# Will this change to a Trainium2 kernel pass its check?

The kernel runs 3 model parts in a row (whispd, granmoe, helium) on the 8 cores of one Trainium2 chip. It is written with Tile and Bass and kept as a source tree under src/, which a build step joins into one file. The check builds it, runs it in the instruction-level simulator with the race detector on, and compares the outputs with a reference. The source before the change passes.

## The change

~~~diff
--- a/src/schedule.py
+++ b/src/schedule.py
@@ -37,31 +37,38 @@
     norms.normalize(k)
     cross_kv.turned(k, 0, index)
     cross_kv.lifted(k, 0)
-    for i in range(cross_kv.OWN):
-        if i + 1 < cross_kv.OWN:
-            cross_kv.turned(k, i + 1, index)
-            cross_kv.lifted(k, i + 1)
-        cross_kv.products(k, i, index)
+    for i in range(4):
+        cross_kv.turned(k, i + 1, index)
+        cross_kv.lifted(k, i + 1)
+        cross_kv.product_keys(k, i, index)
+        cross_kv.product_values(k, i, index)
         cross_kv.copies(k, i)
         if i == 2:
             norms.turn_in(k)
-        if i == 4:
+        if i == 3:
             wait(k, k.pe, ("vec.qkv", 48), ("ln_a.hi", 3))
             qkv.seed(k)
             biases.emit(k, 1)
-        if i in (3, 5):
-            cross_kv.piece(k, i // 4)
+    cross_kv.piece(k, 0)
     qkv.emit(k, index)
     self_attn.scores(k)
+    cross_kv.product_keys(k, 4, index)
     self_attn.maxima(k)
     self_attn.shift(k)
+    cross_kv.product_values(k, 4, index)
     self_attn.mix(k)
+    cross_kv.turned(k, 5, index)
     self_attn.turned(k)
     out_proj.gather(k, "heads", t.mix_t, t.mix_all, ("self.dve", 7))
+    cross_kv.lifted(k, 5)
+    cross_kv.copies(k, 4)
+    cross_kv.product_keys(k, 5, index)
+    cross_kv.product_values(k, 5, index)
+    cross_kv.copies(k, 5)
+    cross_kv.piece(k, 1)
     out_proj.seed_x(k, index)
     norms.other_gains(k)
     cross_q.seed(k)
-    warm.spin(k, 14)
     out_proj.project(k, "heads", index, "wo", 2, t.mix_all)
     norms.before_cross(k)
     cross_q.emit(k, index)
--- a/src/whispd/cross_kv.py
+++ b/src/whispd/cross_kv.py
@@ -17,16 +17,19 @@
     t = k.t
     wait(k, k.act, ("kv.turned", i + 1), ("kv.pv", max(i - 1, 0)))
     k.act.copy(out=t.mem_t[:, i % 2], in_=k.pb[7][:, 0:768].rearrange("p (c r) -> p c r", c=6)).then_inc(k.sem("kv.mem_t"), 1)
-def products(k, i, index):
+def product_keys(k, i, index):
     t, ps, mem_t = k.t, k.ps[5 + i % 2], k.t.mem_t[:, i % 2]
     if i == 0:
         need(k, k.pe, index, "wck.0")
-        need(k, k.pe, index, "wcv.0")
         wait(k, k.pe, ("bias.dve", 3))
     wait(k, k.pe, ("kv.keys", max(2 * i - 2, 0)), ("kv.mem_t", i + 1))
     for n, (out, cols) in enumerate(pair_and_third(ps, 128)):
         last = chain(k.pe, out, [(t.wck[:, c, cols], mem_t[:, c, :]) for c in range(6)], opens=n == 0)
     last.then_inc(k.sem("kv.pk"), 1)
+def product_values(k, i, index):
+    t, mem_t = k.t, k.t.mem_t[:, i % 2]
+    if i == 0:
+        need(k, k.pe, index, "wcv.0")
     wait(k, k.pe, ("kv.vals", max(i - 1, 0)))
     chain(k.pe, k.ps[i % 2][:, 0:192], [(mem_t[:, c, :], t.wcv[:, c, :]) for c in range(6)], opens=True).then_inc(k.sem("kv.pv"), 1)
 def copies(k, i):
~~~

## Review

The change splits products in src/whispd/cross_kv.py and moves most calls of batches 4 and 5 to places between and behind the self-attention calls. What is the order of calls in src/schedule.py before the change?

~~~text
$ cat -n src/schedule.py | sed -n '1,80p'
1	from src.common import consts, exchange, stream, tables, vectors, warm
2	from src.common.order import wait
3	from src.granmoe import combine, experts
4	from src.granmoe import loads as granmoe_loads
5	from src.granmoe import tokens as granmoe_tokens
6	from src.helium import attend, cache, output
7	from src.helium import loads as helium_loads
8	from src.helium import qkv as helium_qkv
9	from src.helium import tokens as helium_tokens
10	from src.whispd import biases, cross_attn, cross_kv, cross_q, handover, loads, mlp, norms, out_proj, qkv, self_attn
11	def emit(k):
12	    early, late = granmoe_loads.weights(k)
13	    every = loads.weights(k) + early + helium_loads.cached_keys(k) + late + helium_loads.weights(k)
14	    index = {load.name: i for i, load in enumerate(every)}
15	    enter(k, every)
16	    whispd(k, index)
17	    granmoe(k, index)
18	    helium(k, index)
19	    settle(k)
20	def enter(k, every):
21	    vectors.fetch(k, k.sp, "kv", loads.group(k, "kv"))
22	    stream.issue(k, every)
23	    tables.logs(k)
24	    k.locate()
25	    consts.emit(k)
26	    exchange.meet(k)
27	    for name in ("gain", "qkv", "cross", "mlp"):
28	        vectors.fetch(k, k.pool, name, loads.group(k, name))
29	    vectors.fetch(k, k.pool, "granmoe", granmoe_loads.vectors(k))
30	    vectors.fetch(k, k.pool, "helium", helium_loads.vectors(k))
31	def whispd(k, index):
32	    t = k.t
33	    k.pe.wait_ge(k.sem("consts.pool"), 1)
34	    wait(k, k.pe, ("vec.kv", 32), ("consts.dve", 2))
35	    norms.statistics(k, index)
36	    biases.emit(k, 0)
37	    norms.normalize(k)
38	    cross_kv.turned(k, 0, index)
39	    cross_kv.lifted(k, 0)
40	    for i in range(cross_kv.OWN):
41	        if i + 1 < cross_kv.OWN:
42	            cross_kv.turned(k, i + 1, index)
43	            cross_kv.lifted(k, i + 1)
44	        cross_kv.products(k, i, index)
45	        cross_kv.copies(k, i)
46	        if i == 2:
47	            norms.turn_in(k)
48	        if i == 4:
49	            wait(k, k.pe, ("vec.qkv", 48), ("ln_a.hi", 3))
50	            qkv.seed(k)
51	            biases.emit(k, 1)
52	        if i in (3, 5):
53	            cross_kv.piece(k, i // 4)
54	    qkv.emit(k, index)
55	    self_attn.scores(k)
56	    self_attn.maxima(k)
57	    self_attn.shift(k)
58	    self_attn.mix(k)
59	    self_attn.turned(k)
60	    out_proj.gather(k, "heads", t.mix_t, t.mix_all, ("self.dve", 7))
61	    out_proj.seed_x(k, index)
62	    norms.other_gains(k)
63	    cross_q.seed(k)
64	    warm.spin(k, 14)
65	    out_proj.project(k, "heads", index, "wo", 2, t.mix_all)
66	    norms.before_cross(k)
67	    cross_q.emit(k, index)
68	    out_proj.seed_bias(k)
69	    cross_attn.emit(k)
70	    cross_attn.finish(k)
71	    out_proj.gather(k, "heads2", t.mix_t2, t.mix_all2, ("cross.mix_t", 1))
72	    mlp.seed(k)
73	    warm.spin(k, 18, bank=3)
74	    consts.emit_folds(k)
75	    out_proj.project(k, "heads2", index, "wco", 6, t.mix_all2)
76	    norms.before_mlp(k)
77	    tables.gelu(k)
78	    mlp.up(k, index)
79	    mlp.quarter(k)
80	    tables.logs(k)
~~~

The change splits products in src/whispd/cross_kv.py into keys and values. Which banks, semaphores and engines do turned, lifted, products, copies and piece use in that file?

~~~text
$ cat -n src/whispd/cross_kv.py | sed -n '1,80p'
1	from src.common import exchange
2	from src.common.matmul import chain
3	from src.common.order import wait
4	from src.common.stream import need
5	from src.common.transpose import turn
6	from src.whispd import biases
7	from src.whispd.config import E, HEADS
8	from src.whispd.qkv import pair_and_third
9	OWN = 6
10	PIECES = ((0, 4), (4, 6))
11	def turned(k, i, index):
12	    t = k.t
13	    need(k, k.pe, index, f"mem.{(0, 1, 1, 3, 3, 3)[i]}")
14	    wait(k, k.pe, ("kv.mem_t", i))
15	    turn(k.pe, [(k.pb[7][:, c * 128 : c * 128 + 128], t.mem[:, i, c:768:6]) for c in range(6)], t.ident).then_inc(k.sem("kv.turned"), 1)
16	def lifted(k, i):
17	    t = k.t
18	    wait(k, k.act, ("kv.turned", i + 1), ("kv.pv", max(i - 1, 0)))
19	    k.act.copy(out=t.mem_t[:, i % 2], in_=k.pb[7][:, 0:768].rearrange("p (c r) -> p c r", c=6)).then_inc(k.sem("kv.mem_t"), 1)
20	def products(k, i, index):
21	    t, ps, mem_t = k.t, k.ps[5 + i % 2], k.t.mem_t[:, i % 2]
22	    if i == 0:
23	        need(k, k.pe, index, "wck.0")
24	        need(k, k.pe, index, "wcv.0")
25	        wait(k, k.pe, ("bias.dve", 3))
26	    wait(k, k.pe, ("kv.keys", max(2 * i - 2, 0)), ("kv.mem_t", i + 1))
27	    for n, (out, cols) in enumerate(pair_and_third(ps, 128)):
28	        last = chain(k.pe, out, [(t.wck[:, c, cols], mem_t[:, c, :]) for c in range(6)], opens=n == 0)
29	    last.then_inc(k.sem("kv.pk"), 1)
30	    wait(k, k.pe, ("kv.vals", max(i - 1, 0)))
31	    chain(k.pe, k.ps[i % 2][:, 0:192], [(mem_t[:, c, :], t.wcv[:, c, :]) for c in range(6)], opens=True).then_inc(k.sem("kv.pv"), 1)
32	def copies(k, i):
33	    t = k.t
34	    wait(k, k.dve, ("kv.pk", i + 1))
35	    biases.keys_out(k, t.keys_c[0:E, i], k.ps[5 + i % 2], 0, 128, k.sem("kv.keys"))
36	    wait(k, k.act, ("kv.pv", i + 1))
37	    by_head = k.ps[i % 2][:, 0:192].rearrange("r (h e) -> r h e", h=HEADS)
38	    k.act.copy(out=t.values_c[:, i, :, 0:E], in_=by_head).then_inc(k.sem("kv.vals"), 1)
39	def piece(k, n):
40	    t, (lo, hi) = k.t, PIECES[n]
41	    wait(k, k.pool, ("kv.keys", 2 * hi), ("kv.vals", hi))
42	    flat = lambda ap: ap.rearrange("p i h e -> p (i h e)")
43	    exchange.across_halves(k, f"kv.in{n}", [
44	        (flat(t.keys_c[0:E, OWN + lo : OWN + hi]), flat(t.keys_c[0:E, lo:hi])),
45	        (flat(t.values_c[:, OWN + lo : OWN + hi]), flat(t.values_c[:, lo:hi])),
46	    ])
~~~

The two files show that cross_kv.py writes ps[5 + i % 2] for keys, ps[i % 2] for values and pb[7] for turned memory. Still to be checked are whether batches 4 and 5 share a bank with self-attention, the reuse of the mem_t slots, and the engine order. Which banks and semaphores does self_attn.py use?

~~~text
$ cat -n src/whispd/self_attn.py | sed -n '1,80p'
1	from src.common import softmax
2	from src.common.kinds import ds
3	from src.common.matmul import chain
4	from src.common.order import wait
5	from src.common.transpose import turn
6	from src.whispd.config import E, HEADS, ROWS, SCALE, WIDE
7	SHIFTED = (4, 2)
8	def scores(k):
9	    t, ps, pe = k.t, k.ps, k.pe
10	    ident = t.ident[0:ROWS, 0:ROWS]
11	    wait(k, pe, ("consts.pool", 5), ("qkv.act", 2), ("qkv.dve", 2))
12	    for bank, heads in ((4, (0, 1)), (2, (2,))):
13	        n = len(heads)
14	        wide = t.mask[:, ds(k.at.pe_mask, 192)].rearrange("q (o r) -> q o r", o=1).broadcast_to([ROWS, n, 192])
15	        chain(pe, ps[bank][0:ROWS, 0 : n * 192].rearrange("q (h r) -> q h r", h=n), [(ident, wide)], opens=True)
16	        for i, h in enumerate(heads):
17	            last = chain(pe, ps[bank][0:ROWS, i * 192 : i * 192 + 192], [(t.queries[0:E, h, :], t.keys[0:E, h, :])])
18	        last.then_inc(k.sem("self.pe"), 1)
19	def maxima(k):
20	    t, ps, pe = k.t, k.ps, k.pe
21	    done, dve = k.sem("self.pe"), k.sem("self.dve")
22	    k.dve.wait_ge(done, 1)
23	    softmax.negated_max(k.dve, t.neg[:, 0:2], ps[4][0:ROWS, 0:384].rearrange("q (h r) -> q h r", h=2)).then_inc(dve, 1)
24	    k.dve.wait_ge(done, 2)
25	    softmax.negated_max(k.dve, t.neg[:, 2:3], ps[2][0:ROWS, 0:192]).then_inc(dve, 1)
26	    wait(k, pe, ("qkv.act", 3), ("self.dve", 2))
27	    for h in range(HEADS):
28	        last = softmax.max_row(pe, ps[3][E : E + 1, h * 96 : h * 96 + 96], t.neg[:, h : h + 1], t.ident)
29	    last.then_inc(done, 1)
30	    k.act.wait_ge(done, 3)
31	    k.act.copy(out=t.queries[E : E + 1], in_=ps[3][E : E + 1, 0:288].rearrange("e (h q) -> e h q", h=3)).then_inc(k.sem("self.act"), 1)
32	def shift(k):
33	    t, ps, pe = k.t, k.ps, k.pe
34	    done = k.sem("self.pe")
35	    strip = t.mask_t[:].rearrange("r j q -> r (j q)")
36	    for j, bank in enumerate(SHIFTED):
37	        hidden = strip[:, ds(k.at.pe_mask + 96 * j, 96)].rearrange("r (o q) -> r o q", o=1).broadcast_to([ROWS, HEADS, 96])
38	        chain(pe, ps[bank][0:ROWS, 0:288].rearrange("r (h q) -> r h q", h=3), [(t.ident[0:ROWS, 0:ROWS], hidden)], opens=True)
39	    wait(k, pe, ("self.act", 1))
40	    for j, bank in enumerate(SHIFTED):
41	        for h in range(HEADS):
42	            last = chain(pe, ps[bank][0:ROWS, h * 96 : h * 96 + 96], [(t.keys[:, h, j * 96 : j * 96 + 96], t.queries[:, h, :])])
43	        last.then_inc(done, 1)
44	        k.act.wait_ge(done, 4 + j)
45	        softmax.weights(k.act, t.probs[:, j, :], ps[bank][0:ROWS, 0:288], SCALE).then_inc(k.sem("self.act"), 1)
46	def mix(k):
47	    t, ps, pe = k.t, k.ps, k.pe
48	    done = k.sem("self.pe")
49	    wait(k, pe, ("consts.dve", 3))
50	    for j in range(2):
51	        wait(k, pe, ("self.act", 2 + j))
52	        for h in range(HEADS):
53	            last = chain(pe, ps[3][0:ROWS, h * WIDE : h * WIDE + WIDE], [(t.probs[:, j, h * 96 : h * 96 + 96], t.values[:, j, h, :])], opens=j == 0 and h == 0)
54	    last.then_inc(done, 1)
55	    k.dve.wait_ge(done, 6)
56	    mixed = ps[3][0:ROWS, 0 : HEADS * WIDE].rearrange("q (h e) -> q h e", h=HEADS)
57	    softmax.divide(k.dve, t.mixed[:].rearrange("q (h e) -> q h e", h=HEADS), mixed, t.inverse[:], k.sem("self.dve"), 2, t.v_bias[0:ROWS, 1, :])
58	def turned(k):
59	    t, done = k.t, k.sem("self.pe")
60	    wait(k, k.pe, ("self.dve", 6))
61	    turn(k.pe, [(k.pb[4][0:32, j * 96 : j * 96 + 96], t.mixed[:, j:192:6]) for j in range(6)], t.ident).then_inc(done, 1)
62	    k.dve.wait_ge(done, 7)
63	    k.dve.tensor_copy(out=t.mix_t[:], in_=k.pb[4][0:32, 0:576]).then_inc(k.sem("self.dve"), 1)
~~~

The diff shows that qkv.emit now follows the products and copies of only four batches and that keys and values of batch 4 come after the self-attention scores. Which banks do seed and emit in qkv.py write through pair_and_third, and do any semaphores order them after cross_kv.py?

~~~text
$ cat -n src/whispd/qkv.py | sed -n '1,80p'
1	from src.common.kinds import ds
2	from src.common.matmul import chain, row
3	from src.common.order import wait
4	from src.common.stream import need
5	from src.whispd import biases
6	from src.whispd.config import B_Q, E, ROWS
7	def pair_and_third(bank, n):
8	    return ((bank[:, 0:n], slice(0, 2 * E)), (bank[0:E, n : 2 * n], slice(2 * E, 3 * E)))
9	def seed(k):
10	    wait(k, k.pe, ("vec.qkv", 48), ("consts.dve", 2))
11	    for i, (out, cols) in enumerate(pair_and_third(k.ps[4], 192)):
12	        row(k.pe, out, k.t.rows[0:1, B_Q + cols.start : B_Q + cols.stop], k.t.ones[0:1, 0:192], opens=i == 0)
13	def emit(k, index):
14	    t, ps, pe = k.t, k.ps, k.pe
15	    done = k.sem("qkv.pe")
16	    wait(k, pe, ("ln_a.lo", 3), ("ln_a.hi", 3))
17	    for bank, name in ((4, "wq"), (2, "wk")):
18	        need(k, pe, index, name + ".0")
19	        for i, (out, cols) in enumerate(pair_and_third(ps[bank], 192)):
20	            last = chain(pe, out, [(getattr(t, name)[:, c, cols], t.h_t[:, c, :]) for c in range(6)], opens=bank == 2 and i == 0)
21	        last.then_inc(done, 1)
22	    need(k, pe, index, "wv.0")
23	    wait(k, pe, ("bias.dve", 6))
24	    for j in range(2):
25	        last = chain(pe, ps[3][0:ROWS, j * 192 : j * 192 + 192], [(t.h_t[:, c, j * 96 : j * 96 + 96], t.wv[:, c, :]) for c in range(6)], opens=j == 0)
26	    last.then_inc(done, 1)
27	    copies(k)
28	def copies(k):
29	    t, ps, act, dve = k.t, k.ps, k.sem("qkv.act"), k.sem("qkv.dve")
30	    k.act.wait_ge(k.sem("qkv.pe"), 1)
31	    mine = ds(k.at.act_rows, 96)
32	    both = ps[4][0:E, 0:384].rearrange("e (h q) -> e h q", h=2)
33	    k.act.copy(out=t.queries[0:E, 0:3:2, :], in_=both[:, :, mine]).then_inc(act, 1)
34	    k.act.copy(out=t.queries[0:E, 1, :], in_=ps[4][E : 2 * E, mine]).then_inc(act, 1)
35	    wait(k, k.dve, ("qkv.pe", 2), ("bias.dve", 6))
36	    biases.keys_out(k, t.keys[0:E], ps[2], 1, 192, dve)
37	    k.act.wait_ge(k.sem("qkv.pe"), 3)
38	    k.act.copy(out=t.values[:, :, :, 0:E], in_=ps[3][0:ROWS, 0:384].rearrange("r (j h e) -> r j h e", j=2, h=3)).then_inc(act, 1)
~~~

The listing of src/schedule.py shows that out_proj.gather, seed_x and project stand after self-attention, and the diff puts batch 5 from lifted(5) on between gather and seed_x, with turned(5) ahead of self_attn.turned. Which banks, queues and waits do these functions use?

~~~text
$ cat -n src/whispd/out_proj.py | sed -n '1,80p'
1	from src.common import exchange
2	from src.common.kinds import ds
3	from src.common.matmul import chain, row
4	from src.common.order import wait
5	from src.common.stream import need
6	from src.whispd.config import B_CO, B_O, ROWS
7	HALVES = ((0, 0, 512), (1, 512, 768))
8	def seed_x(k, index):
9	    need(k, k.pe, index, "x")
10	    wait(k, k.pe, ("vec.cross", 64))
11	    x = k.t.x[:].rearrange("q p d -> q (p d)")
12	    for bank, lo, hi in HALVES:
13	        out = k.ps[bank][0:ROWS, 0 : hi - lo]
14	        chain(k.pe, out, [(k.t.ident[0:ROWS, 0:ROWS], x[:, ds(k.at.pe_half + lo, hi - lo)])], opens=True)
15	        row(k.pe, out, k.t.ones[0:1, 0:96], k.t.rows[0:1, B_O + lo : B_O + hi])
16	def seed_bias(k):
17	    wait(k, k.pe, ("vec.mlp", 80), ("ln_c.dve", 5), ("ln_c.act", 3))
18	    for bank, lo, hi in HALVES:
19	        row(k.pe, k.ps[bank][0:ROWS, 0 : hi - lo], k.t.ones[0:1, 0:96], k.t.rows[0:1, B_CO + lo : B_CO + hi])
20	def gather(k, name, src, out, after):
21	    wait(k, k.pool, after)
22	    exchange.within_half(k, name, lambda g, member: (out[32 * g : 32 * g + 32].rearrange("p j q -> p (j q)"), src[:]))
23	def project(k, name, index, weights, pieces, mixed):
24	    w = getattr(k.t, weights)
25	    for i in range(max(pieces - 3, 0), pieces):
26	        need(k, k.pe, index, f"{weights}.{i}")
27	    exchange.landed(k, k.pe, name, 32)
28	    for bank, lo, hi in HALVES:
29	        chain(k.pe, k.ps[bank][0:ROWS, 0 : hi - lo], [(mixed[:, j, :], w[:, j, lo:hi]) for j in range(6)]).then_inc(k.sem(name + ".pe"), 1)
30	def residual(k, name):
31	    return [(k.ps[bank][0:ROWS, 0 : hi - lo], lo, [(name + ".pe", bank + 1)]) for bank, lo, hi in HALVES]
~~~

cross_kv.py shows semaphores kv.turned, kv.mem_t, kv.pk, kv.pv, kv.keys and kv.vals. Which other lines of src/ increment, clear or wait on these names?

~~~text
$ grep -rnE 'kv\.(turned|mem_t|pk|pv|keys|vals|in)' src
src/schedule.py:38:    cross_kv.turned(k, 0, index)
src/schedule.py:42:            cross_kv.turned(k, i + 1, index)
src/schedule.py:116:    sent = {"meet": 16, "heads": 32, "kv.in0": 16, "kv.in1": 16, "heads2": 32, "slices": 32, "x2_in": 16, "x2": 16, "y1_in": 16, "mix_h": 16, "y1": 8}
src/whispd/cross_attn.py:17:        exchange.landed(k, k.pe, f"kv.in{r - 1}", 16)
src/whispd/cross_attn.py:38:    wait(k, k.pe, ("cross.exp", u - 1) if u >= 2 else ("kv.mem_t", 6))
src/whispd/cross_attn.py:55:    wait(k, k.pe, ("kv.keys", 12), ("kv.vals", 6))
src/whispd/cross_kv.py:14:    wait(k, k.pe, ("kv.mem_t", i))
src/whispd/cross_kv.py:15:    turn(k.pe, [(k.pb[7][:, c * 128 : c * 128 + 128], t.mem[:, i, c:768:6]) for c in range(6)], t.ident).then_inc(k.sem("kv.turned"), 1)
src/whispd/cross_kv.py:18:    wait(k, k.act, ("kv.turned", i + 1), ("kv.pv", max(i - 1, 0)))
src/whispd/cross_kv.py:19:    k.act.copy(out=t.mem_t[:, i % 2], in_=k.pb[7][:, 0:768].rearrange("p (c r) -> p c r", c=6)).then_inc(k.sem("kv.mem_t"), 1)
src/whispd/cross_kv.py:26:    wait(k, k.pe, ("kv.keys", max(2 * i - 2, 0)), ("kv.mem_t", i + 1))
src/whispd/cross_kv.py:29:    last.then_inc(k.sem("kv.pk"), 1)
src/whispd/cross_kv.py:30:    wait(k, k.pe, ("kv.vals", max(i - 1, 0)))
src/whispd/cross_kv.py:31:    chain(k.pe, k.ps[i % 2][:, 0:192], [(mem_t[:, c, :], t.wcv[:, c, :]) for c in range(6)], opens=True).then_inc(k.sem("kv.pv"), 1)
src/whispd/cross_kv.py:34:    wait(k, k.dve, ("kv.pk", i + 1))
src/whispd/cross_kv.py:35:    biases.keys_out(k, t.keys_c[0:E, i], k.ps[5 + i % 2], 0, 128, k.sem("kv.keys"))
src/whispd/cross_kv.py:36:    wait(k, k.act, ("kv.pv", i + 1))
src/whispd/cross_kv.py:38:    k.act.copy(out=t.values_c[:, i, :, 0:E], in_=by_head).then_inc(k.sem("kv.vals"), 1)
src/whispd/cross_kv.py:41:    wait(k, k.pool, ("kv.keys", 2 * hi), ("kv.vals", hi))
src/whispd/cross_kv.py:43:    exchange.across_halves(k, f"kv.in{n}", [
src/whispd/mlp.py:28:    exchange.left(k, k.act, ("kv.in0", 16), ("kv.in1", 16))
~~~

The lines show seed_x in out_proj.py waiting on x and vec.cross, not kv.vals, while it opens ps[0] and ps[1], now behind copies 4 and 5. Does wait in src/common/order.py add any ordering besides the counts named?

~~~text
$ cat -n src/common/order.py | sed -n '1,60p'
1	def wait(k, engine, *conditions):
2	    for name, count in conditions:
3	        engine.wait_ge(k.sem(name), count)
~~~

wait in order.py adds only the named counts, and seed_x holds none from ACT copies 4 and 5. The lines show need in turned, product_keys, product_values and seed_x. What does need in src/common/stream.py wait on?

~~~text
$ cat -n src/common/stream.py | sed -n '1,80p'
1	RING, TRICKLE = 8, 3
2	class Load:
3	    def __init__(self, name, dst, src, after=(), trickle=False):
4	        self.name, self.dst, self.src, self.after, self.trickle = name, dst, src, after, trickle
5	def slot(k, i):
6	    return k.sem(f"stream.{i % RING}")
7	def complete(k, engine, i):
8	    engine.wait_ge(slot(k, i), 16 * (i // RING + 1))
9	def issue(k, loads):
10	    for i, load in enumerate(loads):
11	        for name, count in load.after:
12	            k.sp.wait_ge(k.sem(name), count)
13	        ahead = i - (TRICKLE if load.trickle else RING)
14	        if ahead >= 0:
15	            complete(k, k.sp, ahead)
16	        if load.trickle and i >= RING:
17	            complete(k, k.sp, i - RING)
18	        k.sp.dma_start(out=load.dst, in_=load.src).then_inc(slot(k, i), 16)
19	def need(k, engine, index, name):
20	    complete(k, engine, index[name])
~~~

The grep shows that src/whispd/cross_attn.py waits on kv.in, kv.mem_t 6, kv.keys 12 and kv.vals 6. Which engine order stands ahead of these waits, and which banks does the file use?

~~~text
$ cat -n src/whispd/cross_attn.py | sed -n '1,80p'
1	from concourse import mybir
2	from src.common import exchange, softmax
3	from src.common.kinds import FREE
4	from src.common.matmul import chain
5	from src.common.order import wait
6	from src.common.transpose import turn
7	from src.whispd.config import E, HEADS, ROWS, SCALE, TILES, WIDE
8	ROUNDS = 3
9	RING = 2
10	SHIFTED = (5, 7)
11	def scores(k, r):
12	    t, (h, j) = k.t, divmod(r, ROUNDS)
13	    bank = k.ps[2 + r % RING]
14	    if r == 0:
15	        wait(k, k.pe, ("cq.act", 2))
16	    if r in (1, 2):
17	        exchange.landed(k, k.pe, f"kv.in{r - 1}", 16)
18	    if r >= RING:
19	        before, step = divmod(r - RING, ROUNDS)
20	        wait(k, k.pe, ("cross.max", 4 * before + step + 1))
21	    chain(k.pe, bank[0:ROWS, :].rearrange("q (i r) -> q i r", i=4), [(t.queries_c[0:E, h, :], t.keys_c[0:E, 4 * j : 4 * j + 4, h, :])], opens=True).then_inc(k.sem("cross.s"), 1)
22	    k.dve.wait_ge(k.sem("cross.s"), r + 1)
23	    softmax.negated_max(k.dve, t.neg9[:, r : r + 1], bank[0:ROWS, :]).then_inc(k.sem("cross.max"), 1)
24	    if j == ROUNDS - 1:
25	        k.dve.wait_ge(k.sem("cross.max"), 4 * h + 3)
26	        k.dve.tensor_reduce(out=t.neg[:, h : h + 1], in_=t.neg9[:, 3 * h : 3 * h + 3], axis=FREE, op=mybir.AluOpType.min).then_inc(k.sem("cross.max"), 1)
27	def max_row(k, h):
28	    t = k.t
29	    wait(k, k.pe, ("cross.max", 4 * h + 4), ("cross.row", h))
30	    src = k.ps[4][E : E + 1, h * 96 : h * 96 + 96]
31	    softmax.max_row(k.pe, src, t.neg[:, h : h + 1], t.ident).then_inc(k.sem("cross.r"), 1)
32	def row_copy(k, h):
33	    k.act.wait_ge(k.sem("cross.r"), h + 1)
34	    k.act.copy(out=k.t.queries_c[E : E + 1, h, :], in_=k.ps[4][E : E + 1, h * 96 : h * 96 + 96]).then_inc(k.sem("cross.row"), 1)
35	def shifted(k, h, j):
36	    t, u = k.t, ROUNDS * h + j
37	    bank = k.ps[SHIFTED[u % 2]]
38	    wait(k, k.pe, ("cross.exp", u - 1) if u >= 2 else ("kv.mem_t", 6))
39	    wait(k, k.pe, ("cross.row", h + 1))
40	    for i in range(4):
41	        last = k.pe.matmul(bank[:, i * 96 : i * 96 + 96], lhsT=t.keys_c[:, 4 * j + i, h, :], rhs=t.queries_c[:, h, :], start=i == 0, stop=True, skip_group_check=True)
42	    last.then_inc(k.sem("cross.st"), 1)
43	    k.act.wait_ge(k.sem("cross.st"), u + 1)
44	    out = t.probs_c[:, h, 4 * j : 4 * j + 4, :]
45	    softmax.weights(k.act, out, bank[:, 0:384].rearrange("r (i q) -> r i q", i=4), SCALE).then_inc(k.sem("cross.exp"), 1)
46	def mix(k, h):
47	    t = k.t
48	    for i in range(TILES):
49	        if i % 4 == 0:
50	            wait(k, k.pe, ("cross.exp", ROUNDS * h + i // 4 + 1))
51	        last = chain(k.pe, k.ps[6][0:ROWS, h * WIDE : h * WIDE + WIDE], [(t.probs_c[:, h, i, :], t.values_c[:, i, h, :])], opens=h == 0 and i == 0)
52	    if h == HEADS - 1:
53	        last.then_inc(k.sem("cross.pv"), 1)
54	def emit(k):
55	    wait(k, k.pe, ("kv.keys", 12), ("kv.vals", 6))
56	    scores(k, 0)
57	    scores(k, 1)
58	    scores(k, 2)
59	    scores(k, 3)
60	    max_row(k, 0)
61	    row_copy(k, 0)
62	    scores(k, 4)
63	    shifted(k, 0, 0)
64	    scores(k, 5)
65	    shifted(k, 0, 1)
66	    shifted(k, 0, 2)
67	    scores(k, 6)
68	    max_row(k, 1)
69	    row_copy(k, 1)
70	    scores(k, 7)
71	    shifted(k, 1, 0)
72	    scores(k, 8)
73	    mix(k, 0)
74	    shifted(k, 1, 1)
75	    shifted(k, 1, 2)
76	    max_row(k, 2)
77	    row_copy(k, 2)
78	    mix(k, 1)
79	    shifted(k, 2, 0)
80	    shifted(k, 2, 1)
~~~

The lines show PSUM banks addressed as k.ps and k.pb, and tiles as k.t. Where in src/ are ps, pb, mem_t, mix_t, keys_c and values_c placed?

~~~text
$ grep -rnE 'k\.ps =|k\.pb =|self\.ps|self\.pb|psum|mem_t|keys_c|values_c|mix_all|mix_t' src
src/main.py:16:    with slab, banks as psum:
src/main.py:17:        k = Context(tc, ins, psum, shared.PLACES + whispd_plan.PLACES + granmoe_plan.PLACES + helium_plan.PLACES)
src/schedule.py:60:    out_proj.gather(k, "heads", t.mix_t, t.mix_all, ("self.dve", 7))
src/schedule.py:65:    out_proj.project(k, "heads", index, "wo", 2, t.mix_all)
src/schedule.py:71:    out_proj.gather(k, "heads2", t.mix_t2, t.mix_all2, ("cross.mix_t", 1))
src/schedule.py:75:    out_proj.project(k, "heads2", index, "wco", 6, t.mix_all2)
src/common/arena.py:26:def banks(psum):
src/common/arena.py:27:    wide = psum[:, :].bitcast(BF16)
src/common/arena.py:28:    f32 = [psum[:, 512 * b : 512 * (b + 1)] for b in range(8)]
src/common/arena.py:34:        nc.psum_tensor("banks", [128, 8 * 512], F32),
src/common/consts.py:16:    dve.memset(t.values_c[:, 0:6, :, 64], 1.0).then_inc(d, 1)
src/common/consts.py:22:    for step, out in enumerate((t.keys[64:65], t.keys_c[64:65]), 3):
src/common/context.py:4:    def __init__(self, tc, ins, psum, placings):
src/common/context.py:9:        self.ps, self.pb = arena.banks(psum)
src/whispd/cross_attn.py:21:    chain(k.pe, bank[0:ROWS, :].rearrange("q (i r) -> q i r", i=4), [(t.queries_c[0:E, h, :], t.keys_c[0:E, 4 * j : 4 * j + 4, h, :])], opens=True).then_inc(k.sem("cross.s"), 1)
src/whispd/cross_attn.py:38:    wait(k, k.pe, ("cross.exp", u - 1) if u >= 2 else ("kv.mem_t", 6))
src/whispd/cross_attn.py:41:        last = k.pe.matmul(bank[:, i * 96 : i * 96 + 96], lhsT=t.keys_c[:, 4 * j + i, h, :], rhs=t.queries_c[:, h, :], start=i == 0, stop=True, skip_group_check=True)
src/whispd/cross_attn.py:51:        last = chain(k.pe, k.ps[6][0:ROWS, h * WIDE : h * WIDE + WIDE], [(t.probs_c[:, h, i, :], t.values_c[:, i, h, :])], opens=h == 0 and i == 0)
src/whispd/cross_attn.py:91:    k.dve.tensor_copy(out=t.mix_t2[:], in_=k.pb[2][0:32, 0:576]).then_inc(k.sem("cross.mix_t"), 1)
src/whispd/cross_kv.py:14:    wait(k, k.pe, ("kv.mem_t", i))
src/whispd/cross_kv.py:19:    k.act.copy(out=t.mem_t[:, i % 2], in_=k.pb[7][:, 0:768].rearrange("p (c r) -> p c r", c=6)).then_inc(k.sem("kv.mem_t"), 1)
src/whispd/cross_kv.py:21:    t, ps, mem_t = k.t, k.ps[5 + i % 2], k.t.mem_t[:, i % 2]
src/whispd/cross_kv.py:26:    wait(k, k.pe, ("kv.keys", max(2 * i - 2, 0)), ("kv.mem_t", i + 1))
src/whispd/cross_kv.py:28:        last = chain(k.pe, out, [(t.wck[:, c, cols], mem_t[:, c, :]) for c in range(6)], opens=n == 0)
src/whispd/cross_kv.py:31:    chain(k.pe, k.ps[i % 2][:, 0:192], [(mem_t[:, c, :], t.wcv[:, c, :]) for c in range(6)], opens=True).then_inc(k.sem("kv.pv"), 1)
src/whispd/cross_kv.py:35:    biases.keys_out(k, t.keys_c[0:E, i], k.ps[5 + i % 2], 0, 128, k.sem("kv.keys"))
src/whispd/cross_kv.py:38:    k.act.copy(out=t.values_c[:, i, :, 0:E], in_=by_head).then_inc(k.sem("kv.vals"), 1)
src/whispd/cross_kv.py:44:        (flat(t.keys_c[0:E, OWN + lo : OWN + hi]), flat(t.keys_c[0:E, lo:hi])),
src/whispd/cross_kv.py:45:        (flat(t.values_c[:, OWN + lo : OWN + hi]), flat(t.values_c[:, lo:hi])),
src/whispd/plan.py:40:    ("mix_t", [32, 576], BF16),
src/whispd/plan.py:41:    ("mix_all", [128, 6, 96], BF16),
src/whispd/plan.py:43:    ("keys_c", [65, 12, 3, 128], BF16),
src/whispd/plan.py:44:    ("values_c", [128, 12, 3, 65], BF16),
src/whispd/plan.py:45:    ("mem_t", [128, 2, 6, 128], BF16),
src/whispd/plan.py:46:    ("mix_t2", [32, 576], BF16),
src/whispd/plan.py:47:    ("mix_all2", [128, 6, 96], BF16),
src/whispd/plan.py:54:OVER_KEYS, _ = lay("state", AT["keys_c"], [
src/whispd/plan.py:58:OWN, OVER_END = lay("state", AT["keys_c"] + 7680, [("own", [24, 768], BF16)])
src/whispd/plan.py:60:assert OVER_END <= AT["values_c"]
src/whispd/plan.py:61:OVER_MEM, _ = lay("state", AT["mem_t"] + 1536, [("y0_rest", [64, 768], BF16)])
(47 lines in all)
~~~

The grep shows src/main.py entering slab and banks and building Context. Does main.py use a Tile context that would add waits between engines, or does it leave every order to the explicit semaphores?

~~~text
$ cat -n src/main.py | sed -n '1,40p'
1	from src import schedule
2	from src.common import arena
3	from src.common import plan as shared
4	from src.common.context import Context
5	from src.granmoe import config as granmoe
6	from src.granmoe import plan as granmoe_plan
7	from src.helium import config as helium
8	from src.helium import plan as helium_plan
9	from src.whispd import config as whispd
10	from src.whispd import plan as whispd_plan
11	def input_shard_spec():
12	    return {**whispd.SPEC, **granmoe.SPEC, **helium.SPEC}
13	def tile_stack_whispd_granmoe_helium_kernel(tc, ins, outs):
14	    nc = tc.nc
15	    slab, banks = arena.slab(nc)
16	    with slab, banks as psum:
17	        k = Context(tc, ins, psum, shared.PLACES + whispd_plan.PLACES + granmoe_plan.PLACES + helium_plan.PLACES)
18	        with tc.tile_critical(name="stack", no_gpsimd_drain=True):
19	            schedule.emit(k)
20	        y0, y1, y2 = outs
21	        nc.sync.dma_start(out=y2[:, :], in_=k.t.y2[:].rearrange("b r c -> b (r c)"))
22	        nc.scalar.dma_start(out=y0[0:128, :], in_=k.t.y0[:])
23	        nc.sync.dma_start(out=y1[:, :], in_=k.t.y1[:])
24	        nc.scalar.dma_start(out=y0[128:192, :], in_=k.t.y0_rest[:])
~~~

main.py puts the whole schedule in one tile_critical section with raw slab and banks. How do the docs describe synchronization inside a critical section?

~~~text
$ grep -rnE 'tile_critical|[Cc]ritical section' docs/trainium-docs/programming-models/02-tile.md
(library or docs, not printed)
~~~

The Tile page says that inside a critical section Tile puts no waits of its own between the instructions, so only explicit semaphores order PE seed_x after ACT copies. PE meets no kv.vals 5 or 6 before seed_x opens ps[0] and ps[1]. Does the check report ACT copies 4 and 5 against those writes?

## Verdict

1. The change moves the products of batch 4 between the self-attention calls, and the products of batch 5 and the copies of both batches behind them. copies(4) and copies(5) now stand between out_proj.gather and out_proj.seed_x.
2. ps[0] and ps[1]: cross_kv.py:36-38 has ACT read values 4 from ps[0] and values 5 from ps[1]. Before, those copies preceded qkv.copies on ACT, and self_attn.py:11 made PE wait for qkv.act 2, so out_proj.py:14 wrote later.
3. Now product_values(5) waits for kv.vals 4, and seed_x (out_proj.py:9-10) for x and vec.cross. Of the ACT counts PE has waited for by then, kv.mem_t 6 from lifted(5) lies furthest along ACT's order, and lifted(5) precedes copies(4). kv.vals 6 is awaited at cross_attn.py:55, too late. main.py:18 opens a tile_critical section, inside which Tile puts no waits of its own between the instructions. Nothing orders the write after the ACT reads: this fires.
4. mem_t: lifted(5) waits for kv.pv 4, and values(3) last read slot 1; closed.
5. ps[5], ps[6]: kv.keys 6 and 8 guard reuse, cross_attn.py:55 the next; pb[7]: kv.mem_t 6 guards it. These are closed.
6. Queues: PE issues turned(5) before ACT's lifted(5), and products before copies. A cycle is unlikely.

Forecast: data race.

## The check

~~~text
tile_stack_whispd_granmoe_helium.py: 45 modules, 1498 lines
E   concourse.bass_interp.WorkerRaceCondition: Worker process crashed during simulation: 1 (exit code 1), 2 (exit code 1), 3 (exit code 1), 4 (exit code 1), 5 (exit code 1), 6 (exit code 1), 7 (exit code 1), 8 (exit code 1)
E   Worker 1 raised bass_rust.PsumBankConflict: PSUM bank conflict (core 0): PE WRITE(banks) and the earlier Activation READ(banks) both use PSUM bank 0, partitions 0-31, and nothing orders them: the earlier instruction is Activation instruction #24 and engine PE is only synchronized with Activation instructions through #23. Two engines may not access one 2048-byte PSUM bank within the same 32-partition quadrant at the same time, reads included and whether or not their bytes overlap (here partitions 0-127 on Activation and 0-95 on PE): the bank is one single-ported RAM per partition and the hardware does not arbitrate. On trn2 the NEFF runs to completion and NRT reports TRAINIUM_NC_ERROR_TYPE_PSUM_COLLISION (NRT_EXEC_COMPLETED_WITH_ERR, code 1004), a colliding read can return corrupted data and a colliding Activation or DVE write is mostly dropped; measured for every pairing of a PE write, an Activation read or write and a DVE read or write in one block, clean across quadrants and across banks. Order the two with a semaphore wait, or put them on different banks. (neuron-cc's schedule
E   Prior Instruction I-4911 : ACT TensorCopy wait:S[kv.pv]>=5 out=[dt.bfloat16@timed_kernel/values_c_139_set+780:[[2340, 128], [65, 3], [1, 64]]] in=[dt.float32@banks_set:[[4096, 128], [1, 192]]]  update:S[kv.vals]++1 layer=timed_kernel
E   Current Instruction I-6480 :  PE Matmult out=[dt.float32@banks_set:[[4096, 96], [1, 512]]] in=[dt.bfloat16@timed_kernel/x_120_set:R[PE_tmp_26530][[1536, 96], [1, 512]], dt.bfloat16@timed_kernel/ident_94_set:[[128, 96], [1, 96]]] start_tensor_calc=True stop_tensor_calc=True tile_size=(128, 128) tile_position=(0, 0)  layer=timed_kernel
E   Prior READ AP: PhysicalAccessPattern(ap=[[4096, 128], [1, 192]], offset=0, dtype=dt.float32, dynamic_ap_info=None, memref='banks', memsetref='banks_set', shape_register=None, bass_ap=None)
E   Current WRITE AP: PhysicalAccessPattern(ap=[[4096, 96], [1, 512]], offset=0, dtype=dt.float32, dynamic_ap_info=None, memref='banks', memsetref='banks_set', shape_register=None, bass_ap=None)
E   Prior Instruction Traceback:
E     File "test_sim_stack_whispd_granmoe_helium.py", line 1161, in test_tile_stack_whispd_granmoe_helium
E       _rtest()
E     File "test_sim_stack_whispd_granmoe_helium.py", line 867, in test_tile_stack_whispd_granmoe_helium
E       _ret = tile_stack_whispd_granmoe_helium_kernel(tc, ins, outs)
E     File "src/main.py:19, in tile_stack_whispd_granmoe_helium_kernel
E       schedule__emit(k)
E     File "src/schedule.py:16, in schedule__emit
E       schedule__whispd(k, index)
E     File "src/schedule.py:64, in schedule__whispd
E       whispd_cross_kv__copies(k, 4)
E     File "src/whispd/cross_kv.py:41, in whispd_cross_kv__copies
E       k.act.copy(out=t.values_c[:, i, :, 0:whispd_config__E], in_=by_head).then_inc(k.sem("kv.vals"), 1)
E   Current Instruction Traceback:
E     File "test_sim_stack_whispd_granmoe_helium.py", line 1161, in test_tile_stack_whispd_granmoe_helium
E       _rtest()
E     File "test_sim_stack_whispd_granmoe_helium.py", line 867, in test_tile_stack_whispd_granmoe_helium
E       _ret = tile_stack_whispd_granmoe_helium_kernel(tc, ins, outs)
E     File "src/main.py:19, in tile_stack_whispd_granmoe_helium_kernel
E       schedule__emit(k)
E     File "src/schedule.py:16, in schedule__emit
E       schedule__whispd(k, index)
E     File "src/schedule.py:69, in schedule__whispd
E       whispd_out_proj__seed_x(k, index)
E     File "src/whispd/out_proj.py:14, in whispd_out_proj__seed_x
E       common_matmul__chain(k.pe, out, [(k.t.ident[0:whispd_config__ROWS, 0:whispd_config__ROWS], x[:, common_kinds__ds(k.at.pe_half + lo, hi - lo)])], opens=True)
E     File "src/common/matmul.py:4, in common_matmul__chain
E       last = pe.matmul(out, lhsT=lhs_t, rhs=rhs, start=opens and i == 0, stop=i == len(pairs) - 1, skip_group_check=True)
E   (The other workers' errors are in this exception's `raised`, and on stderr.)
1 failed
~~~

## Finding the cause

The check reports the bank conflict on bank 0: the PE write of seed_x against the ACT read of copies(4), with PE synchronized one Activation instruction short. Does a wait for kv.vals 6 in seed_x, ahead of both bank writes, let the kernel pass?

The PE matmul of seed_x is the chain call at src/whispd/out_proj.py:14, and the earlier ACT copy of copies(4) is cross_kv.py:38 before the change. That copy waits for kv.pv 5 and raises kv.vals. PE waits for kv.vals 4 in product_values(5) and for kv.mem_t 6, raised by lifted(5), which stands just ahead of copies(4) on ACT; seed_x itself waits for x and vec.cross. The change placed copies(4) and copies(5) between gather and seed_x, so the wait for qkv.act 2 in self_attn.scores no longer covers them. The write to ps[1] has the same gap against copies(5). A PE wait for kv.vals 6 covers both.

~~~diff
--- a/src/whispd/out_proj.py
+++ b/src/whispd/out_proj.py
@@ -7,7 +7,7 @@
 HALVES = ((0, 0, 512), (1, 512, 768))
 def seed_x(k, index):
     need(k, k.pe, index, "x")
-    wait(k, k.pe, ("vec.cross", 64))
+    wait(k, k.pe, ("vec.cross", 64), ("kv.vals", 6))
     x = k.t.x[:].rearrange("q p d -> q (p d)")
     for bank, lo, hi in HALVES:
         out = k.ps[bank][0:ROWS, 0 : hi - lo]
~~~

The kernel likely passes. PE holds seed_x until ACT has finished copies(4) and copies(5), so both bank writes are ordered, and no cycle follows, because the PE products that these copies await stand ahead of seed_x on PE.

~~~text
tile_stack_whispd_granmoe_helium.py: 45 modules, 1498 lines
Relative error of output 0 in the simulator: 4.685e-03
Relative error of output 1 in the simulator: 5.065e-03
Relative error of output 2 in the simulator: 6.042e-03
1 passed
~~~

## Why

The change moves cross_kv.copies(4) and copies(5) from ahead of qkv.emit to between out_proj.gather and seed_x in src/schedule.py. In copies(4) ACT reads the batch 4 values from ps[0], which PE's seed_x then overwrites. The failed run reports a PsumBankConflict on bank 0: PE is synchronized with Activation instructions through #23, while the read is #24. PE's wait for kv.mem_t 6 covers lifted(5), which precedes copies(4) on ACT. With a wait for kv.vals 6 in seed_x the kernel passed. That wait covers copies(5) and ps[1] too, a second gap that the runs do not isolate.

In both passing versions PE waited, before seed_x wrote ps[0] and ps[1], for a count ACT raises in or after copies(5) (qkv.act 2 or kv.vals 6); in the failing one its waits on ACT reached no further than lifted(5).

Read before the verdict: src/schedule.py:1-80, src/whispd/cross_kv.py:1-80, src/whispd/self_attn.py:1-80, src/whispd/qkv.py:1-80, src/whispd/out_proj.py:1-80, src/common/order.py:1-60, src/common/stream.py:1-80, src/whispd/cross_attn.py:1-80, src/main.py:1-40.
